# Will this change to a Trainium2 kernel pass its check?

The kernel runs 3 model parts in a row (gemma1b, dsv2, olmo1) on the 8 cores of one Trainium2 chip. It is written with Tile and Bass and kept as a source tree under src/, which a build step joins into one file. The check builds it, runs it in the instruction-level simulator with the race detector on, and compares the outputs with a reference. The source before the change passes.

## The change

~~~diff
--- a/src/common/consts.py
+++ b/src/common/consts.py
@@ -26,6 +26,8 @@
     "eps": (CONST + 7424, [128, 6], F32),
     "ones32": (CONST + 7456, [128, 1], F32),
     "weights2": (CONST + 7488, [128, 2], BF16),
+    "prbg": (CONST + 7520, [128, 8, 2], BF16),
+    **{f"prb{i}": (210432 + 32 * i, [16, 2], BF16) for i in range(7)},
     "cs1": (CONST + 5536, [128, 2, 48], BF16),
     "csq": (CONST + 5728, [128, 2, 192], BF16),
     "y0t": (CONST + 6528, [128, 9, 48], BF16),
--- a/src/common/exchange.py
+++ b/src/common/exchange.py
@@ -17,6 +17,17 @@
         self._send(i, mine, repeat=pattern)
     def scatter(self, i, mine, pattern="R p S n t -> S p R n t"):
         self._send(i, mine, rearrange=pattern)
+    def probe(self, base, mine, every):
+        tc, cc = self.tc, self.cc
+        for arm in tc.SwitchCoreId(engines=[mybir.EngineType.Pool], n=128):
+            rank = arm.logical % 8
+            if rank:
+                pid, rid, mask = _route(arm, 0)
+                cc.remote_dma(every[rank - 1][:16], mine, remote_sem=cc.sems[base + rank - 1], pid=pid, routing_id=rid, dma_engine_mask=mask)
+            else:
+                phys = [logical_to_physical_core_id(arm.logical + r, arm.node_id_4) for r in range(8)]
+                for r in range(1, 8):
+                    cc.wait_inc(cc.sems[base + r - 1], get_dma_mask_from_physical(phys[r], phys[0]).bit_count(), acquire=[every[r - 1][:16]], block_collective=True)
     def last_send(self):
         return self.cc.last_trigger
     def to_rank0(self, i, mine, place):
--- a/src/schedule.py
+++ b/src/schedule.py
@@ -92,6 +92,10 @@
     down0, down1 = g_layer.lower_loads(env, g)
     more = d_layer.attention_loads(env, d)
     stream.run(([more["w_kv"]], down0, down1, [more["w_q"]], [more["w_lift"]], more["w_o"]))
+    P = [getattr(env.c, f"prb{i}") for i in range(7)]
+    with Round(env.tc, [p[:] for p in P] + [env.c.prbg[:]]) as r:
+        r.gather(7, env.c.ones[:, 0:2], "R p t -> S p R t")
+        r.probe(0, d.wkv[:16, 0, 0:2], P)
     d_ffn.prepare(env, d.gate0, d.gate1, d.up0)
     d_keys.prepare(env, d)
     keys = d_layer.fold_kv(env, d, lambda i: range(3 * i - 12, 3 * i - 9) if i >= 4 else ())
~~~

## Review

No result has been printed yet. The change adds a gather and a probe round in src/schedule.py and new tiles in src/common/consts.py. This read asks how src/common/exchange.py builds Round, gather, scatter and _send, and which semaphores they use.

~~~text
$ cat -n src/common/exchange.py | sed -n '1,70p'
1	from concourse import mybir
2	from concourse.libnrt import get_dma_mask_from_physical, logical_to_physical_core_id, PhysicalAddress
3	CHIP = [list(range(8))]
4	class Round:
5	    def __init__(self, tc, into):
6	        self.tc, self.into = tc, into
7	    def __enter__(self):
8	        self.ctx = self.tc.collective(replica_groups=CHIP, shared_outs=self.into, sems=len(self.into))
9	        self.cc = self.ctx.__enter__()
10	        return self
11	    def __exit__(self, *exc):
12	        return self.ctx.__exit__(*exc)
13	    def _send(self, i, mine, **how):
14	        count = self.cc.remote_dma_broadcast_einops(self.into[i], mine, remote_sem=self.cc.sems[i], **how)
15	        self.cc.wait_inc(self.cc.sems[i], count, acquire=[self.into[i]])
16	    def gather(self, i, mine, pattern="R p n t -> S p R n t"):
17	        self._send(i, mine, repeat=pattern)
18	    def scatter(self, i, mine, pattern="R p S n t -> S p R n t"):
19	        self._send(i, mine, rearrange=pattern)
20	    def last_send(self):
21	        return self.cc.last_trigger
22	    def to_rank0(self, i, mine, place):
23	        tc, cc, every = self.tc, self.cc, self.into[i]
24	        for arm in tc.SwitchCoreId(engines=[mybir.EngineType.Pool], n=128):
25	            rank = arm.logical % 8
26	            if rank:
27	                pid, rid, mask = _route(arm, 0)
28	                cc.remote_dma(place(rank), mine, remote_sem=cc.sems[i], pid=pid, routing_id=rid, dma_engine_mask=mask)
29	            else:
30	                phys = [logical_to_physical_core_id(arm.logical + r, arm.node_id_4) for r in range(8)]
31	                total = sum(get_dma_mask_from_physical(p, phys[0]).bit_count() for p in phys[1:])
32	                cc.wait_inc(cc.sems[i], total, acquire=[every])
33	def _route(arm, rank):
34	    phys = logical_to_physical_core_id(arm.logical - arm.logical % 8 + rank, arm.node_id_4)
35	    to = PhysicalAddress.from_phys(phys, node_id=arm.node_id_4)
36	    return to.pnc, to.rid, get_dma_mask_from_physical(int(arm) % 128, phys)
37	def on_rank0(tc, body):
38	    for arm in tc.SwitchCoreId(engines=[mybir.EngineType.SP], n=128):
39	        if arm.logical % 8 == 0:
40	            body()
~~~

The lines show that Round requests one semaphore per tile, and that gather waits without block_collective. The new Round stands in src/schedule.py after a stream.run line. This read asks what surrounds it, and what runs before and after it in the schedule.

~~~text
$ cat -n src/schedule.py | sed -n '80,159p'
80	        stream.sent(env.lanes)
81	        stream.gate()
82	        stream.batch(lifts[2])
83	        g_attn_out.run(env, g)
84	        r.gather(3, g.h20[:])
85	        r.gather(4, g.h21[:])
86	        stream.sent(env.lanes, [g.pause])
87	        r.gather(5, g.h2c[:])
88	        setup.fill_rest(nc, env.lanes, env.arena, env.c, t)
89	def gemma_ffn(env, g, d):
90	    stream = env.stream
91	    stream.gate()
92	    down0, down1 = g_layer.lower_loads(env, g)
93	    more = d_layer.attention_loads(env, d)
94	    stream.run(([more["w_kv"]], down0, down1, [more["w_q"]], [more["w_lift"]], more["w_o"]))
95	    d_ffn.prepare(env, d.gate0, d.gate1, d.up0)
96	    d_keys.prepare(env, d)
97	    keys = d_layer.fold_kv(env, d, lambda i: range(3 * i - 12, 3 * i - 9) if i >= 4 else ())
98	    queries = d_layer.fold_q(env, d, lambda i: (i - 2,) if 2 <= i < 8 else range(6, 9) if i == 8 else ())
99	    g_ffn.first(env, g, keys, queries)
100	def dsv2_attention(env, d, g, o):
101	    nc, tc, stream = env.nc, env.tc, env.stream
102	    lifts = d_layer.lift_loads(env, d)
103	    with Round(tc, [g.sumsa0[:], g.sumsa1[:], d.yall0[:], d.yall1[:], d.latall[:]]) as r:
104	        r.scatter(0, g.parta0[:])
105	        r.scatter(1, g.parta1[:])
106	        stream.sent(env.lanes)
107	        stream.gate()
108	        stream.batch(lifts[0])
109	        g_ffn.lift_piece(env, g, 0, 4)
110	        nc.scalar.preload_act_table_set(LOG_EXP)
111	        g_fold.run(env, g, False, d.y0a)
112	        r.gather(2, d.y0a[:, :FOLDED, :])
113	        r.gather(3, d.y0a[:, FOLDED:, :])
114	        d_latent.run(env, d)
115	        r.gather(4, d.lat[:])
116	        stream.sent(env.lanes, [g.pause])
117	        stream.gate()
118	        stream.run([load] for load in lifts[1:3])
119	        nc.scalar.preload_act_table_set(GELU)
120	        g_ffn.lift_piece(env, g, 4, 7, banks=(3, 4, 6))
121	        d_ffn.prepare(env, d.up1)
122	        d_ffn.prepare_lower(env, d)
123	        stream.batch(lifts[3])
124	        nc.scalar.preload_act_table_set(LOG_EXP)
125	        d_queries.squares(env, d)
126	        d_queries.products(env, d, 0)
127	        d_queries.products(env, d, 1)
128	        d_queries.turn(env, d)
129	        d_keys.rotary(env, d)
130	        d_keys.run(env, d)
131	    env.nc.gpsimd.tensor_copy(env.c.y0t[:, :, :OWN], d.y0a[:])
132	    d_scores.run(env, d)
133	def dsv2_out(env, d, g, o):
134	    stream = env.stream
135	    with Round(env.tc, [d.sumsx[:], d.sums0[:], d.sums1[:], d.hall2a[:], d.hall2b0[:], d.hall2b1[:], g.sumsb[:]]) as r:
136	        d_mix.start(env, d)
137	        r.scatter(0, d.partx[:])
138	        d_mix.products(env, d, 0)
139	        r.scatter(1, d.part0[:])
140	        d_mix.products(env, d, 1)
141	        r.scatter(2, d.part1[:])
142	        g_ffn.lower_piece(env, g, 0, 4)
143	        d_attn_out.run(env, d, False)
144	        r.gather(3, d.h2a[:])
145	        g_ffn.lower_piece(env, g, 4, 9)
146	        r.scatter(6, g.partb[:])
147	        d_attn_out.run(env, d, True)
148	        r.gather(4, d.h2b0[:])
149	        r.gather(5, d.h2b1[:])
150	        stream.sent(env.lanes, [g.pause, g.pause, g.pause])
151	        env.nc.scalar.preload_act_table_set(SILU)
152	        d_ffn.lift(env, d)
153	def dsv2_ffn(env, d, g, o):
154	    stream = env.stream
155	    stream.gate()
156	    stream.run(d_layer.lower_loads(env, d))
157	    more = o_layer.loads(env, o)
158	    stream.run((more["k"][:2], more["k"][2:]))
159	    env.nc.scalar.preload_act_table_set(LOG_EXP)
~~~

The diff shows the new tiles at CONST + 7520 and at 210432 upward, but not the value of CONST. This grep asks where CONST and the arena's other regions and limits are set in src.

~~~text
$ grep -rnE 'CONST\b|20[0-9]{4}|21[0-9]{4}|def (lay|place|tile)|c\.[a-z]*\bprb' src
src/olmo1/output.py:20:def place(every):
src/main.py:15:def tile_stack_gemma1b_dsv2_olmo1_kernel(tc, ins, outs):
src/gemma1b/output.py:11:def place(every):
src/gemma1b/plan.py:1:from src.common.arena import BF16, CONST, F32, WEIGHT as W, WORK as A
src/gemma1b/plan.py:52:    "x1b": (CONST + 1920, [128, 9, 16], F32),
src/common/arena.py:4:CONST, WORK, WEIGHT, END = 0, 7616, 61696, 212800
src/common/arena.py:12:    def lay(self, prefix, table):
src/common/setup.py:23:def place(nc, arena):
src/common/consts.py:3:from src.common.arena import BF16, CONST, F32
src/common/consts.py:15:    "ident": (CONST, [128, 128], BF16),
src/common/consts.py:16:    "ones": (CONST + 256, [128, 128], BF16),
src/common/consts.py:17:    "ident32": (CONST + 512, [128, 128], F32),
src/common/consts.py:18:    "turn32": (CONST + 1024, [128, 128], BF16),
src/common/consts.py:19:    "turn64": (CONST + 1280, [128, 128], BF16),
src/common/consts.py:20:    "gain": (CONST + 1536, [128, ROWS], F32),
src/common/consts.py:21:    "mask1": (CONST + 1920, [128, 2, 384], BF16),
src/common/consts.py:22:    "mask2": (CONST + 3456, [128, 2, 256], BF16),
src/common/consts.py:23:    "cos2": (CONST + 4480, [128, 256], BF16),
src/common/consts.py:24:    "sin2": (CONST + 4992, [128, 256], BF16),
src/common/consts.py:25:    "pos": (CONST + 5504, [128, 6], F32),
src/common/consts.py:26:    "eps": (CONST + 7424, [128, 6], F32),
src/common/consts.py:27:    "ones32": (CONST + 7456, [128, 1], F32),
src/common/consts.py:28:    "weights2": (CONST + 7488, [128, 2], BF16),
src/common/consts.py:29:    "cs1": (CONST + 5536, [128, 2, 48], BF16),
src/common/consts.py:30:    "csq": (CONST + 5728, [128, 2, 192], BF16),
src/common/consts.py:31:    "y0t": (CONST + 6528, [128, 9, 48], BF16),
src/dsv2/plan.py:1:from src.common.arena import BF16, CONST, F32, WEIGHT as W, WORK as A
src/dsv2/plan.py:16:    "y0a": (CONST + 5536, [128, 9, 32], BF16),
src/build.py:181:    def place(name):
~~~

The lines show that the probe passes block_collective=True, an argument that the printed _send and to_rank0 do not pass. This grep asks where lib/concourse defines and uses block_collective.

~~~text
$ grep -rnE block_collective lib/concourse
(library or docs, not printed)
~~~

The lines show that the probe reads d.wkv[:16, 0, 0:2] as its source. This grep asks where wkv is placed, loaded and written in src.

~~~text
$ grep -rnE 'wkv|w_kv' src
src/schedule.py:94:    stream.run(([more["w_kv"]], down0, down1, [more["w_q"]], [more["w_lift"]], more["w_o"]))
src/dsv2/latent.py:7:    uses = [m.y0a, m.sq, m.rs, m.wkv, m.wkr, m.lat, m.latg, m.lsq, m.lrs, c.ones, c.gain, c.eps, b[5], b[6], b[7]]
src/dsv2/latent.py:14:                w = m.wkv[:, k, 128 * n : 128 * n + 128] if n < L else m.wkr[:, k, :]
src/dsv2/layer.py:7:    loads = {name: (w, rows(env, name)) for w, name in ((m.wkv, "w_kv"), (m.wq, "w_q"), (m.lift, "w_lift"))}
src/dsv2/layer.py:28:            _fold(env.nc, s, m, env.c, m.wkv, k, freed, [(m.wkv[:, k, :512], lambda ap: ap[:, :512]), rotary])
src/dsv2/layer.py:29:    return (m.wkv, m.wkr, m.wtmp, env.c.gain), work
src/dsv2/plan.py:3:    "wkv": (W + 69312, [128, 16, 576], BF16),
~~~

The grep of lib/concourse pointed to tile.py lines 771 to 806 for the block_collective branch. This read asks which orders that branch sets among the operations of a collective.

~~~text
$ cat -n lib/concourse/tile.py | sed -n '750,829p'
(library or docs, not printed)
~~~

The greps show CONST = 0, WORK = 7616 and END = 212800, so prbg lies below WORK. They show wkv at W + 69312 in src/dsv2/plan.py, and the diff puts prb0 to prb6 from 210432, in the weight region that starts at 61696. This read asks which dsv2 tiles cover those bytes.

~~~text
$ cat -n src/dsv2/plan.py | sed -n '1,80p'
1	from src.common.arena import BF16, CONST, F32, WEIGHT as W, WORK as A
2	TABLE = {
3	    "wkv": (W + 69312, [128, 16, 576], BF16),
4	    "wq": (W + 87744, [128, 16, 384], BF16),
5	    "wqr": (W + 100032, [128, 9, 128], BF16),
6	    "lift": (W + 104128, [128, 4, 512], BF16),
7	    "wo": (W + 108224, [128, 2, 2048], BF16),
8	    "gate0": (W + 116480, [128, 5568], BF16),
9	    "gate1": (W + 127616, [128, 5568], BF16),
10	    "up0": (W, [128, 5568], BF16),
11	    "up1": (W + 11136, [128, 5568], BF16),
12	    "down0": (W + 22272, [128, 6, 1024], BF16),
13	    "down1": (W + 34560, [128, 6, 1024], BF16),
14	    "wkr": (A + 25152, [128, 9, 128], BF16),
15	    "wtmp": (A + 39712, [128, 2, 576], F32),
16	    "y0a": (CONST + 5536, [128, 9, 32], BF16),
17	    "yall0": (W + 138752, [128, 8, 5, 32], BF16),
18	    "yall1": (W + 141312, [128, 8, 4, 32], BF16),
19	    "sqall": (W + 143360, [128, 9, 256], BF16),
20	    "rsq": (A + 53952, [128, 2], F32),
21	    "xga": (A + 13280, [128, 16, 6], F32),
22	    "xgb": (A + 13664, [128, 16, 26], F32),
23	    "sq": (A + 15328, [128, 9, 32], BF16),
24	    "sqa": (A + 15328, [128, 16, 6], BF16),
25	    "sqb": (A + 15520, [128, 16, 26], BF16),
26	    "lv": (A + 13280, [128, 4, 256], BF16),
27	    "rs": (A + 17376, [128, 32], F32),
28	    "lat": (A + 17504, [128, 5, 32], BF16),
29	    "latg": (A + 17824, [128, 4, 32], F32),
30	    "lsq": (A + 18336, [128, 4, 32], BF16),
31	    "lrs": (A + 18592, [128, 32], F32),
32	    "mixa": (A + 18720, [128, 2, 48], BF16),
33	    "mixb": (A + 18912, [128, 2, 208], BF16),
34	    "latall": (A + 29920, [128, 8, 5, 32], BF16),
35	    "q": (A + 32480, [128, 3, 256], BF16),
36	    "kn": (A + 34016, [128, 2, 256], BF16),
37	    "kr": (A + 16352, [128, 2, 256], BF16),
38	    "v": (A + 36064, [128, 2, 256], BF16),
39	    "t": (A + 47008, [128, 2, 256], F32),
40	    "kt": (A + 20736, [128, 2, 256], F32),
41	    "sm": (W + 146944, [128, 4, 256], F32),
42	    "st": (A + 53888, [128, 16], F32),
43	    "p": (W + 138752, [128, 4, 256], BF16),
44	    "inv": (W + 140800, [128, 2, 256], F32),
45	    "pt": (W + 144896, [128, 2, 2, 256], BF16),
46	    "partx": (A + 37088, [128, 8, 16, 6], BF16),
47	    "part0": (A + 38624, [128, 8, 8, 26], BF16),
48	    "part1": (A + 41952, [128, 8, 8, 26], BF16),
49	    "sumsx": (A + 22848, [128, 8, 16, 6], BF16),
50	    "sums0": (A + 24384, [128, 8, 8, 26], BF16),
51	    "sums1": (A + 27712, [128, 8, 8, 26], BF16),
52	    "x1": (A + 32480, [128, 16, 32], F32),
53	    "h2a": (A + 16352, [128, 16, 6], BF16),
54	    "h2b0": (A + 16544, [128, 8, 26], BF16),
55	    "h2b1": (A + 16960, [128, 8, 26], BF16),
56	    "hall2a": (A + 3328, [128, 8, 16, 6], BF16),
57	    "hall2b0": (A + 4864, [128, 8, 8, 26], BF16),
58	    "hall2b1": (A + 8192, [128, 8, 8, 26], BF16),
59	    "ha": (A + 17504, [128, 16, 48], BF16),
60	    "hb0": (A + 37088, [128, 8, 208], BF16),
61	    "hb1": (A + 40416, [128, 8, 208], BF16),
62	    "act": (A + 34560, [128, 3, 208], F32),
63	    "hida": (A + 19744, [128, 6, 48], BF16),
64	    "hidb": (A, [128, 6, 208], BF16),
65	    "parta": (A + 23232, [128, 8, 16, 6], BF16),
66	    "sumsa": (A + 24768, [128, 8, 16, 6], BF16),
67	    "partb0": (A + 37920, [128, 8, 8, 26], BF16),
68	    "partb1": (A + 41248, [128, 8, 8, 26], BF16),
69	    "sumsb0": (A + 44576, [128, 8, 8, 26], BF16),
70	    "sumsb1": (A + 47904, [128, 8, 8, 26], BF16),
71	    "y1t": (A + 51232, [128, 16, 32], BF16),
72	    "nat0": (A + 23232, [128, 1024], BF16),
73	    "nat1": (A + 20736, [128, 1024], BF16),
74	}
~~~

The lines show that a blocking wait holds the later sends of the token on Pool, and that prb0 to prb6 (210432 to 210656) lie inside d.sm, from 61696 + 146944 = 208640 for 4096 bytes. This grep asks where the stream, lanes, remote and Pool operations stand in src.

~~~text
$ grep -rnE 'class |def (batch|run|sent|gate)|remote_|\.collective|transpose|last_send|SwitchCoreId|to_rank0|add_manual_dep|\.sm\b|schedule_order|priority' src
src/olmo1/mix.py:4:def run(env, m):
src/olmo1/output.py:17:            last = nc.tensor.transpose(half(b[7])[:SEQS, 128 * n : 128 * n + 128], m.yt[:, SEQS * n : SEQS * n + SEQS], c.ident[:, :])
src/olmo1/cache.py:4:def run(env, m, chunk):
src/olmo1/cache.py:16:                end = nc.tensor.transpose(bank[:, 128 * i : 128 * i + 128], keys[:, at + i, :], c.ident[:, :])
src/olmo1/scores.py:22:        done = s.pe.up(nc.tensor.transpose(b[1][:PAIRS, :128], m.s[:, :], c.ident32[:, :]))
src/olmo1/scores.py:48:        flipped = pe.up(nc.tensor.transpose(half(b[2])[:, :PAIRS], m.p[:PAIRS, :], c.ident[:PAIRS, :PAIRS]))
src/olmo1/scores.py:49:        flopped = pe.up(nc.tensor.transpose(half(b[6])[:, :PAIRS], m.ps[:PAIRS, :], c.ident[:PAIRS, :PAIRS]))
src/olmo1/token.py:3:def run(env, m):
src/gemma1b/mix.py:3:def run(env, m):
src/gemma1b/queries.py:4:def run(env, m):
src/gemma1b/output.py:19:        env.tc.add_manual_dep(piece.ins, after.ins.name, late, reason="the send goes first")
src/gemma1b/fold.py:4:def run(env, m, second, out):
src/gemma1b/scores.py:4:def run(env, m):
src/gemma1b/scores.py:6:    uses = [m.qt, m.rq, m.kvall, m.vt, m.v, m.sm, m.p, m.pt, m.st, c.mask1, c.ident, *b[:5]]
src/gemma1b/scores.py:18:                last = nc.tensor.transpose(half(b[4])[:, 256 * i + 128 * part : 256 * i + 128 * part + 128], m.vt[:, part, 128 * i : 128 * i + 128], c.ident[:, :])
src/gemma1b/scores.py:20:        groups = [(b[g][:ROWS, :384], c.mask1[:ROWS, g, :], m.sm[:ROWS, g, :], m.p[:ROWS, g, :], m.st[:ROWS, 4 * g : 4 * g + 4], ready[g]) for g in range(2)]
src/gemma1b/scores.py:27:                last = nc.tensor.transpose(half(b[2 + g])[:, ROWS * i : ROWS * i + ROWS], m.p[:ROWS, g, 128 * i : 128 * i + 128], c.ident[:ROWS, :ROWS])
src/gemma1b/attn_out.py:4:def run(env, m):
src/gemma1b/entry.py:14:        last = nc.tensor.transpose(half(bank)[:, tokens * k : tokens * k + tokens], spread[:, k, :], ident)
src/gemma1b/entry.py:48:            last = nc.tensor.transpose(half(b[7])[:, 48 * k : 48 * k + 48], m.xo[:OWN, 128 * k : 128 * k + 128], c.ident[:OWN, :OWN])
src/gemma1b/keys.py:5:def run(env, m, t):
src/schedule.py:36:def run(tc, ins, outs, stack):
src/schedule.py:178:        r.to_rank0(6, g.nat[:48, :], g_output.place(y0))
src/schedule.py:204:        on_rank0(tc, lambda: g_output.store(env, y0, outs[0], after=r.last_send()))
src/schedule.py:207:        r.to_rank0(7, d.nat0[:32, :], g_output.place(y1[0]))
src/schedule.py:211:        r.to_rank0(8, d.nat1[:32, :], g_output.place(y1[1]))
src/schedule.py:213:        r.to_rank0(9, o.y[:48, :], o_output.place(o.rows))
src/common/arena.py:5:class Arena:
src/common/stream.py:1:class Stream:
src/common/stream.py:7:    def sent(self, lanes, pause=()):
src/common/stream.py:15:    def gate(self):
src/common/stream.py:17:    def batch(self, *loads, queue=None):
src/common/stream.py:29:    def run(self, batches):
src/common/order.py:2:class Engine:
src/common/order.py:29:class Engines:
src/common/order.py:36:class Line:
src/common/order.py:57:class Section:
src/common/order.py:104:class Lanes:
src/common/setup.py:68:        rows = s.pe.up(nc.tensor.transpose(half(b[0])[:, 0:count], t.grow[:count, :], c.ident[:count, :count]))
src/common/setup.py:75:            last = nc.tensor.transpose(half(bank)[:, 48 * i : 48 * i + 48], t.own[:48, i, :], c.ident[:48, :48])
(62 lines in all)
~~~

The last result shows to_rank0 used in src/schedule.py lines 178 to 213 and the Stream class in src/common/stream.py. This read asks how sent, gate, batch and run order the weight loads around sends.

~~~text
$ cat -n src/common/stream.py | sed -n '1,60p'
1	class Stream:
2	    DEPTH = 8
3	    def __init__(self, tc):
4	        self.tc, self.turn = tc, 0
5	        self.sems = [tc.alloc_semaphore(f"stream{i}") for i in range(self.DEPTH)]
6	        self.left, self.ticks, self.need = tc.alloc_semaphore("left"), 0, 0
7	    def sent(self, lanes, pause=()):
8	        with lanes.section("sent", list(pause[:1])) as s:
9	            s.pool.up(self.tc.nc.gpsimd.nop())
10	            for t in pause:
11	                self.tc.nc.gpsimd.wait_ge(s.pool.sem, s.pool.n)
12	                s.pool.up(self.tc.nc.gpsimd.memset(t[:], 0.0))
13	            self.tc.nc.gpsimd.nop().then_inc(self.left, 1)
14	        self.ticks += 1
15	    def gate(self):
16	        self.need = self.ticks
17	    def batch(self, *loads, queue=None):
18	        queue = queue or self.tc.nc.sync
19	        sem = self.sems[self.turn % self.DEPTH]
20	        loads = list(loads)
21	        tensors = list({id(load[0]): load[0] for load in loads}.values())
22	        with self.tc.tile_critical(name=f"load{self.turn}", done={(sem, 16 * len(loads)): [t[:] for t in tensors]}):
23	            if self.need:
24	                queue.wait_ge(self.left, self.need)
25	                self.need = 0
26	            for tensor, source, *dst in loads:
27	                queue.dma_start(dst[0] if dst else tensor[:], source).then_inc(sem, 16)
28	        self.turn += 1
29	    def run(self, batches):
30	        for loads in batches:
31	            self.batch(*loads)
32	def pieces(tensor, source, cuts, dst=None):
33	    dst = tensor[:] if dst is None else dst
34	    edges = [0, *cuts, source.shape[1]]
35	    return [(tensor, source[:, a:z, :], dst[:, a:z, :]) for a, z in zip(edges, edges[1:])]
~~~

The lines read so far do not show how remote_dma checks its shapes or what mask_count it increments. This grep asks where lib/concourse defines remote_dma, get_dma_mask_from_physical, SwitchCoreId and NUM_COLLECTIVE_SEM_LANES.

~~~text
$ grep -rnE 'def remote_dma|def get_dma_mask_from_physical|NUM_COLLECTIVE_SEM_LANES|def remote_wait_inc|def SwitchCoreId' lib/concourse
(library or docs, not printed)
~~~

The grep pointed to lib/concourse/tile.py line 1108 for remote_dma; the stream.py lines show Pool raising left in sent. This read asks what a point-to-point send waits for and what shapes it refuses.

~~~text
$ cat -n lib/concourse/tile.py | sed -n '1080,1142p'
(library or docs, not printed)
~~~

The grep pointed to lib/concourse/tile.py line 2623 for SwitchCoreId. This read asks what the switch and its join add on Pool and how tile orders carry over them.

~~~text
$ cat -n lib/concourse/tile.py | sed -n '2620,2699p'
(library or docs, not printed)
~~~

The switch and send lines show padding at the join and Tile's own completion semaphores, and no length limit. Does the check confirm that the added round completes and changes no output?

## Verdict

1. The change adds a round before d_ffn.prepare: a gather into prbg, then seven point-to-point sends to rank 0, whose Pool executes seven waits.
2. Deadlock: those waits hold later Pool sends of the token. Rank 0 sends gather 7 first. A peer's probe waits for its own w_kv load, first in stream.run; its gate needs left, raised in sent at line 86, ahead of the probe. No printed line makes it need rank 0's later work. The masks of wait and send name the same pair of cores.
3. Semaphores: slots 0 to 6 each have one sender, slot 7 the gather. The join pads the other arms. This is weighed as closed by the documentation of tile.py.
4. Memory: prbg ends at 7520 + 32 = 7552, below WORK 7616. prb0 to prb6 end at 210432 + 6 * 32 + 4 = 210628, inside d.sm (208640 to 212736). d_scores.run comes later. The tiles of setup and olmo1 there were not read: open, likely ordered by shared_outs.
5. The fold later overwrites wkv; without local_sem, Tile's completion semaphore orders it behind the probe's read.
6. The weightiest risk is the deadlock of step 2, which likely does not occur.

Forecast: passes.

## The check

~~~text
tile_stack_gemma1b_dsv2_olmo1.py: 48 modules, 1997 lines
Relative error of output 0 in the simulator: 5.159e-03
Relative error of output 1 in the simulator: 6.776e-03
Relative error of output 2 in the simulator: 7.658e-03
1 passed
~~~

## What the pass rests on

The check passed, which confirms that the round completes; it does not show why. Rank 0's Pool executes seven waits whose counts come from the bits of one DMA mask each. The question here is whether a count of one more than a peer's probe delivers stops the run.

In probe, rank 0 waits on each slot for the number of bits in the mask of the pair phys[r], phys[0], the mask that _route gives to the sender. This equality lets Pool get past a wait that really executes. With one more, no sender of this round raises the slot again, and rank 0 cannot issue the next ready signal, behind which the later sends of the peers stand. Rank 0 should block in its first probe wait, and the peers at the next barrier, so the kernel should deadlock in the run.

~~~diff
--- a/src/common/exchange.py
+++ b/src/common/exchange.py
@@ -27,7 +27,7 @@
             else:
                 phys = [logical_to_physical_core_id(arm.logical + r, arm.node_id_4) for r in range(8)]
                 for r in range(1, 8):
-                    cc.wait_inc(cc.sems[base + r - 1], get_dma_mask_from_physical(phys[r], phys[0]).bit_count(), acquire=[every[r - 1][:16]], block_collective=True)
+                    cc.wait_inc(cc.sems[base + r - 1], get_dma_mask_from_physical(phys[r], phys[0]).bit_count() + 1, acquire=[every[r - 1][:16]], block_collective=True)
     def last_send(self):
         return self.cc.last_trigger
     def to_rank0(self, i, mine, place):
~~~

Deadlock of the run, not of the build: the simulator stops with Pool of worker 1 waiting for the semaphore of a probe slot.

~~~text
tile_stack_gemma1b_dsv2_olmo1.py: 48 modules, 1997 lines
E   concourse.bass_interp.DeadlockException: Deadlock detected!
Core 0 deadlocked waiting for Sem125 (left), sem=3 is_ge 4 in I-11209
Core 0 deadlocked waiting for Sem137 (DMAHOSTGEN1_88), sem=32 is_ge 48 in I-1259
Core 0 deadlocked waiting for Sem137 (DMAHOSTGEN1_88), sem=32 is_ge 48 in I-11171
Core 0 deadlocked waiting for Sem103 (lane_dve0), sem=26 is_ge 33 in I-1333
Core 0 deadlocked waiting for Sem132 (collective_6_88), sem=16 is_ge 17 in I-937:  PL EventSemaphore wait:S[collective_6_88]>=17 wait:S[collective_7_88]>=17  layer=timed_kernel
(cores stuck: [0, 1, 2, 3, 4, 5, 6, 7]; every core's waits and its program are in check.log)
1 failed
~~~

## Why

In probe (src/common/exchange.py), rank 0 waits on Pool, with block_collective=True, on seven slots, each for the bit count of the mask for phys[r] and phys[0]; _route computes the sender's mask for the same pair. The changed kernel passed. With one added to each count, the run deadlocked: on core 0, I-937 on Pool waited for collective_6_88 to reach 17 while it held 16, and all eight cores were stuck. This bears out that a count one above what arrives stops the run; a smaller count was not tried. The runs do not isolate the placement behind the w_kv load, the sharing of bytes with d.sm, or the reuse of slots by later rounds. In these runs, counts taken from the masks of the sending pairs, as to_rank0 also takes them, held, and one more on each probe wait failed.

Read before the verdict: src/common/exchange.py:1-70, src/schedule.py:80-159, lib/concourse/tile.py:750-829, src/dsv2/plan.py:1-80, src/common/stream.py:1-60, lib/concourse/tile.py:1080-1142, lib/concourse/tile.py:2620-2699.
